# Will this change to a Trainium2 kernel pass its check?

The kernel runs 3 model parts in a row (ditl, mixerb, mamba370) on the 8 cores of one Trainium2 chip. It is written with Tile and Bass and kept as a source tree under src/, which a build step joins into one file. The check builds it, runs it in the instruction-level simulator with the race detector on, and compares the outputs with a reference. The source before the change passes.

## The change

~~~diff
--- a/src/common/memory_map.py
+++ b/src/common/memory_map.py
@@ -76,8 +76,10 @@
     _x = _put(f"x{_i}", [128, 1024], BF16, "boot", "norm1", at=110_208 if _i == 0 else None)
 _put("xh", [128, 4, 1024], BF16, "norm1", "norm1")
 _put("hT", [128, 8, 512], BF16, "norm1", "qkv")
-WORK = _put("qz", [128, 2, 512], BF16, "boot", "attn") - 2048
-_put("kz", [128, 2, 512], BF16, "boot", "attn")
+WORK = _put("qz_b", [128, 2, 256], BF16, "boot", "attn") - 1024
+_put("qz_a", [128, 2, 256], BF16, "boot", "attn")
+for _n in "01":
+    _put("kz_" + _n, [128, 512], BF16, "boot", "attn")
 _put("val", [128, 4, 2, 66], BF16, "boot", "attn")
 for _i in range(2):
     _put(f"probT_{_i}", [128, 4, 256], BF16, "attn", "attn")
--- a/src/ditl/attention.py
+++ b/src/ditl/attention.py
@@ -10,24 +10,26 @@
     sb, pe, act, dve = prog.sb, prog.pe, prog.act, prog.dve
     with prog.section("attention") as sec:
         a = Attention(prog, sec)
-        a.scores(0, 1)
-        v = [qkv.values(prog, sec, j) for j in (0, 1)]
-        a.scores(2, 3)
-        v.append(qkv.values(prog, sec, 2))
+        a.scores(0, 1, 2)
+        v = [qkv.values(prog, sec, 0)]
+        a.scores(3)
         a.rows(0)
-        v.append(qkv.values(prog, sec, 3))
+        v.append(qkv.values(prog, sec, 1))
         a.exponentials(0)
         a.rows(1)
-        rest = mod.rest(prog, sec)
-        a.ready = qkv.copy_values(prog, v[-1])
+        v.append(qkv.values(prog, sec, 2))
+        first = qkv.copy_values(prog, 0, v[1])
         a.exponentials(1)
-        a.scores(4, 5)
-        a.lent = own.turn(prog, sec, a.filled[1])
+        v.append(qkv.values(prog, sec, 3))
+        a.ready = qkv.copy_values(prog, 1, v[3])
+        rest = mod.rest(prog, sec, first)
         a.values(0, rest)
         a.values(1)
         a.scale("b")
+        a.scores(4, 5)
+        a.turn("b")
+        a.lent = own.turn(prog, sec, a.filled[1])
         a.scores(6, 7)
-        a.turn("b")
         for group in (2, 3):
             a.rows(group)
             a.exponentials(group)
@@ -35,22 +37,22 @@
             a.values(group)
         a.scale("a")
         a.turn("a")
-        sec.hold(pe, sb("qz"), sb("kz"), sb("val"), sb("ident"), sb("neg_max"), *prog.both("probT"), *prog.both("mix"))
-        sec.hold(act, sb("qz"), *prog.both("probT"), *prog.banks.pairs)
-        sec.hold(dve, sb("stat2"), sb("neg_max"), *prog.both("mix"), *prog.banks.pairs)
+        sec.hold(pe, sb("qz_b"), sb("qz_a"), *prog.both("kz"), sb("val"), sb("ident"), sb("neg_max"), *prog.both("probT"), *prog.both("mix"))
+        sec.hold(act, sb("qz_b"), sb("qz_a"), *prog.both("probT"), *prog.banks.pairs)
+        sec.hold(dve, sb("stat2"), sb("neg_max"), sb("val"), *prog.both("mix"), *prog.banks.pairs)
 class Attention:
     def __init__(self, prog, sec):
         self.prog, self.sec = prog, sec
         self.max, self.filled, self.exped, self.valued, self.scaled, self.sent = {}, {}, {}, {}, {}, {}
         self.tiles = 0
-    def cols(self, group):
-        return slice(HALF, 2 * HALF) if group < 2 else slice(0, HALF)
+    def queries(self, group):
+        return self.prog.sb("qz_b" if group < 2 else "qz_a")[:, group % 2, :]
     def scores(self, *units):
         prog, nc, sb, pe, dve = self.prog, self.prog.nc, self.prog.sb, self.prog.pe, self.prog.dve
         for u in units:
             (qt, head), out = UNITS[u], prog.banks.f32(S_BANKS[u % 3])
             pe.after(self.max.get(u - 3), self.filled.get((u - 3) // 2), self.lent if u == 6 else None)
-            m = pe.up(nc.tensor.matmul(out, sb("qz")[:, head, qt * 128 : (qt + 1) * 128], sb("kz")[:, head, :], start=True, stop=True))
+            m = pe.up(nc.tensor.matmul(out, self.queries(u // 2)[:, qt % 2 * 128 : (qt % 2 + 1) * 128], sb(f"kz_{head}")[:], start=True, stop=True))
             dve.after(m)
             self.max[u] = dve.up(nc.vector.tensor_reduce(sb("neg_max")[:, u : u + 1], out, X, ALU.max, negate=True))
     def rows(self, group):
@@ -61,7 +63,7 @@
             u = 2 * group + i
             inst = nc.tensor.matmul(bank[at : at + 1, i * 128 : (i + 1) * 128], sb("neg_max")[:, u : u + 1], sb("ident")[:], start=True, stop=True)
         act.after(pe.up(inst))
-        self.filled[group] = act.up(nc.scalar.copy(sb("qz")[at : at + 1, group % 2, self.cols(group)], bank[at : at + 1, 0:HALF]))
+        self.filled[group] = act.up(nc.scalar.copy(self.queries(group)[at : at + 1, :], bank[at : at + 1, 0:HALF]))
     def exponentials(self, group):
         prog, nc, sb, pe, act, head = self.prog, self.prog.nc, self.prog.sb, self.prog.pe, self.prog.act, group % 2
         prob = sb(f"probT_{head}")
@@ -73,7 +75,7 @@
             pe.after(self.exped.get(n - 3))
             for i in range(2):
                 kt = 2 * pair + i
-                inst = nc.tensor.matmul(out[:, i * HALF : (i + 1) * HALF], sb("kz")[:, head, kt * 128 : (kt + 1) * 128], sb("qz")[:, head, self.cols(group)],
+                inst = nc.tensor.matmul(out[:, i * HALF : (i + 1) * HALF], sb(f"kz_{head}")[:, kt * 128 : (kt + 1) * 128], self.queries(group),
                                         start=True, stop=True)
             act.after(pe.up(inst), self.valued.get(group - 2))
             self.exped[n] = act.up(nc.scalar.activation(prob[:, 2 * pair : 2 * pair + 2, :].rearrange("p k q -> p (k q)"), out, ACTF.Exp))
--- a/src/ditl/mod.py
+++ b/src/ditl/mod.py
@@ -2,7 +2,7 @@
 from src.common import idle
 ALU, X = mybir.AluOpType, mybir.AxisListType.X
 BANK, COND_BANK = 6, 4
-REST_BANK = 7
+REST_BANK = 6
 FIRST = {"a": 0, "b": 16}
 def project(prog, sec):
     nc, sb, pe, act = prog.nc, prog.sb, prog.pe, prog.act
@@ -23,8 +23,9 @@
     m = act.up(nc.scalar.copy(mine[:], ps[:, 0 : mine.shape[1]]))
     sec.free(m, mine, prog.banks.pair(BANK // 2))
     idle.table(prog, "exp")
-def rest(prog, sec):
+def rest(prog, sec, free):
     nc, sb = prog.nc, prog.sb
+    prog.pe.after(free)
     w, cond, mine, ps = sb("w_mod_b"), sb("cond"), sb("mod_mine_b"), prog.banks.f32(REST_BANK)
     for g in range(mine.shape[1]):
         inst = nc.tensor.matmul(ps[:, g : g + 1], w[:, g * 128 : (g + 1) * 128], cond[:], start=True, stop=True)
--- a/src/ditl/qkv.py
+++ b/src/ditl/qkv.py
@@ -3,7 +3,7 @@
 from src.ditl.mod import add_up, view
 from src.ditl.config import B_K, B_Q, FT, HALF, QK_SCALE, SCALE1, SHIFT1
 ALU, ACTF = mybir.AluOpType, mybir.ActivationFunctionType
-Q_BANK, K_BANK, V_BANK = 4, 7, 6
+Q_BANK, K_BANK, V_BANKS = 4, 3, (6, 7)
 WARM_BANK = 5
 ON_ACT = (2, 3, 7)
 HEADS = (slice(0, 64), slice(64, 128))
@@ -41,40 +41,46 @@
         place(prog, sec, q, k, mq)
 def place(prog, sec, q, k, ready):
     nc, sb, act, dve = prog.nc, prog.sb, prog.act, prog.dve
-    qz, kz, col, eighth = sb("qz"), sb("kz"), sb("col_a"), sb("b_q8")
+    kz, col, eighth = prog.both("kz"), sb("col_a"), sb("b_q8")
     act.after(act.up(nc.scalar.activation(eighth[:], col[:, B_Q : B_Q + 1], ACTF.Copy, scale=QK_SCALE)), ready)
     dve.after(ready)
-    for head, rows in enumerate(HEADS):
-        m_k = act.up(nc.scalar.activation(kz[rows, head, :], k[rows, :], ACTF.Identity, bias=col[rows, B_K : B_K + 1]))
-        m_q = dve.up(nc.vector.tensor_scalar(qz[rows, head, HALF:], q[rows, HALF:], col[rows, B_Q : B_Q + 1], QK_SCALE, ALU.add, ALU.mult))
+    def query(half, head):
+        rows, cols = HEADS[head], slice(HALF, 2 * HALF) if half == "b" else slice(0, HALF)
+        return act.up(nc.scalar.activation(sb("qz_" + half)[rows, head, :], q[rows, cols], ACTF.Identity, bias=eighth[rows, :], scale=QK_SCALE))
+    low, high = HEADS
+    sec.free(act.up(nc.scalar.activation(kz[0][low, :], k[low, :], ACTF.Identity, bias=col[low, B_K : B_K + 1])), kz[0])
+    m_q = dve.up(nc.vector.tensor_scalar(sb("qz_b")[low, 0, :], q[low, HALF:], col[low, B_Q : B_Q + 1], QK_SCALE, ALU.add, ALU.mult))
+    sec.free(m_q, sb("qz_b"))
+    m_k = dve.up(nc.vector.tensor_scalar(kz[1][high, :], k[high, :], col[high, B_K : B_K + 1], None, ALU.add))
+    sec.free(m_k, kz[1])
+    sec.free(query("b", 1), sb("qz_b"))
     act.after(m_q)
-    for head, rows in enumerate(HEADS):
-        m = act.up(nc.scalar.activation(qz[rows, head, 0:HALF], q[rows, 0:HALF], ACTF.Identity, bias=eighth[rows, :], scale=QK_SCALE))
-    sec.free(m_k, kz, prog.banks.pair(K_BANK // 2))
-    sec.free(m_q, qz)
-    sec.free(m, qz, prog.banks.pair(Q_BANK // 2), eighth)
-    for lane, mark in ((act, m), (dve, m_q)):
-        sec.free(mark, sb("mod"), col)
+    query("a", 0)
+    m = query("a", 1)
+    sec.free(m, sb("qz_a"))
+    sec.hold(dve, prog.banks.pair(K_BANK // 2), col, sb("mod"))
+    sec.hold(act, prog.banks.pair(Q_BANK // 2), prog.banks.pair(K_BANK // 2), eighth, sb("mod"), col)
 def values(prog, sec, j):
     nc, sb, pe = prog.nc, prog.sb, prog.pe
-    hT, out = sb("hT"), prog.banks.f32(V_BANK)[:, j * 128 : (j + 1) * 128]
+    hT, out = sb("hT"), prog.banks.f32(V_BANKS[j // 2])[:, j % 2 * 128 : (j % 2 + 1) * 128]
     nc.tensor.matmul(out, sb("ones_row")[0:1, 0:128], sb("b_v")[:], start=True, stop=False)
     for ft in range(FT):
         inst = nc.tensor.matmul(out, hT[:, ft, j * 128 : (j + 1) * 128], sb("w_v")[:, ft, :], start=False, stop=ft == FT - 1)
     m = pe.up(inst)
-    sec.free(m, hT, sb("w_v"), sb("b_v"), sb("ones_row"), prog.banks.pair(V_BANK // 2))
+    sec.free(m, hT, sb("w_v"), sb("b_v"), sb("ones_row"))
     return m
-def copy_values(prog, ready):
-    dst, src = prog.sb("val")[:, :, :, 0:64], prog.banks.f32(V_BANK).rearrange("p (j h e) -> p j h e", j=4, h=2)
+def copy_values(prog, i, ready):
+    dst, src = prog.sb("val")[:, 2 * i : 2 * i + 2, :, 0:64], prog.banks.f32(V_BANKS[i])[:, 0:256].rearrange("p (j h e) -> p j h e", j=2, h=2)
     prog.dve.after(ready)
     return prog.dve.up(prog.nc.vector.tensor_copy(dst, src))
 def frame(prog):
-    nc, pool, qz, kz, val = prog.nc, prog.pool, prog.sb("qz"), prog.sb("kz"), prog.sb("val")
+    nc, sb, pool, kz, val = prog.nc, prog.sb, prog.pool, prog.both("kz"), prog.sb("val")
     with prog.section("frame") as sec:
         for head, rows in enumerate(reversed(HEADS)):
-            nc.gpsimd.memset(qz[rows, head, :], 0.0)
-            pool.after(pool.up(nc.gpsimd.memset(kz[rows, head, :], 0.0)))
-            nc.gpsimd.memset(kz[rows.start : rows.start + 1, head, :], 1.0)
+            for half in "ba":
+                nc.gpsimd.memset(sb("qz_" + half)[rows, head, :], 0.0)
+            pool.after(pool.up(nc.gpsimd.memset(kz[head][rows, :], 0.0)))
+            nc.gpsimd.memset(kz[head][rows.start : rows.start + 1, :], 1.0)
         m = pool.up(nc.gpsimd.memset(val[:, :, :, 64:65], 1.0))
-        sec.free(m, qz, kz, val)
+        sec.free(m, sb("qz_b"), sb("qz_a"), *kz, val)
 
~~~

## Review

The diff splits tiles qz and kz, moves K_BANK from 7 to 3, and spreads the values over banks 6 and 7. The code around the hunks of src/ditl/qkv.py comes first: which engine writes q and k, which waits does place receive, and which tiles and banks does the section release?

~~~text
$ cat -n src/ditl/qkv.py | sed -n '1,80p'
1	from concourse import mybir
2	from src.common import idle
3	from src.ditl.mod import add_up, view
4	from src.ditl.config import B_K, B_Q, FT, HALF, QK_SCALE, SCALE1, SHIFT1
5	ALU, ACTF = mybir.AluOpType, mybir.ActivationFunctionType
6	Q_BANK, K_BANK, V_BANK = 4, 7, 6
7	WARM_BANK = 5
8	ON_ACT = (2, 3, 7)
9	HEADS = (slice(0, 64), slice(64, 128))
10	def project(prog):
11	    nc, sb, banks = prog.nc, prog.sb, prog.banks
12	    pe, act, dve = prog.pe, prog.act, prog.dve
13	    hT, mod, col = sb("hT"), view(prog), sb("col_a")
14	    with prog.section("qkv") as sec:
15	        ready = add_up(prog, sec, "a")
16	        act.after(ready)
17	        dve.after(ready)
18	        made = []
19	        for ft in range(FT):
20	            src = banks.b16(ft // 2)[:, ft % 2 * 512 : (ft % 2 + 1) * 512]
21	            scale, shift = mod[:, SCALE1, ft : ft + 1], mod[:, SHIFT1, ft : ft + 1]
22	            if ft in ON_ACT:
23	                act.after(made[6] if ft == 7 else None)
24	                made.append(act.up(nc.scalar.activation(hT[:, ft, :], src, ACTF.Identity, bias=shift, scale=scale)))
25	            else:
26	                made.append(dve.up(nc.vector.tensor_scalar(hT[:, ft, :], src, scale, shift, ALU.mult, ALU.add)))
27	        sec.free(made[3], banks.pair(0))
28	        sec.free(made[1], banks.pair(0))
29	        sec.free(made[7], banks.pair(1))
30	        sec.free(made[5], banks.pair(1))
31	        idle.keep_warm(prog, sec, WARM_BANK, 2)
32	        q, k = banks.f32(Q_BANK), banks.f32(K_BANK)
33	        for ft in range(FT):
34	            pe.after(made[ft])
35	            nc.tensor.matmul(k, sb("w_k")[:, ft, :], hT[:, ft, :], start=ft == 0, stop=ft == FT - 1)
36	            inst = nc.tensor.matmul(q, sb("w_q")[:, ft, :], hT[:, ft, :], start=ft == 0, stop=ft == FT - 1)
37	        mq = pe.up(inst)
38	        sec.free(mq, sb("w_q"), sb("w_k"))
39	        for made_last in (made[6], made[7]):
40	            sec.free(made_last, hT)
41	        place(prog, sec, q, k, mq)
42	def place(prog, sec, q, k, ready):
43	    nc, sb, act, dve = prog.nc, prog.sb, prog.act, prog.dve
44	    qz, kz, col, eighth = sb("qz"), sb("kz"), sb("col_a"), sb("b_q8")
45	    act.after(act.up(nc.scalar.activation(eighth[:], col[:, B_Q : B_Q + 1], ACTF.Copy, scale=QK_SCALE)), ready)
46	    dve.after(ready)
47	    for head, rows in enumerate(HEADS):
48	        m_k = act.up(nc.scalar.activation(kz[rows, head, :], k[rows, :], ACTF.Identity, bias=col[rows, B_K : B_K + 1]))
49	        m_q = dve.up(nc.vector.tensor_scalar(qz[rows, head, HALF:], q[rows, HALF:], col[rows, B_Q : B_Q + 1], QK_SCALE, ALU.add, ALU.mult))
50	    act.after(m_q)
51	    for head, rows in enumerate(HEADS):
52	        m = act.up(nc.scalar.activation(qz[rows, head, 0:HALF], q[rows, 0:HALF], ACTF.Identity, bias=eighth[rows, :], scale=QK_SCALE))
53	    sec.free(m_k, kz, prog.banks.pair(K_BANK // 2))
54	    sec.free(m_q, qz)
55	    sec.free(m, qz, prog.banks.pair(Q_BANK // 2), eighth)
56	    for lane, mark in ((act, m), (dve, m_q)):
57	        sec.free(mark, sb("mod"), col)
58	def values(prog, sec, j):
59	    nc, sb, pe = prog.nc, prog.sb, prog.pe
60	    hT, out = sb("hT"), prog.banks.f32(V_BANK)[:, j * 128 : (j + 1) * 128]
61	    nc.tensor.matmul(out, sb("ones_row")[0:1, 0:128], sb("b_v")[:], start=True, stop=False)
62	    for ft in range(FT):
63	        inst = nc.tensor.matmul(out, hT[:, ft, j * 128 : (j + 1) * 128], sb("w_v")[:, ft, :], start=False, stop=ft == FT - 1)
64	    m = pe.up(inst)
65	    sec.free(m, hT, sb("w_v"), sb("b_v"), sb("ones_row"), prog.banks.pair(V_BANK // 2))
66	    return m
67	def copy_values(prog, ready):
68	    dst, src = prog.sb("val")[:, :, :, 0:64], prog.banks.f32(V_BANK).rearrange("p (j h e) -> p j h e", j=4, h=2)
69	    prog.dve.after(ready)
70	    return prog.dve.up(prog.nc.vector.tensor_copy(dst, src))
71	def frame(prog):
72	    nc, pool, qz, kz, val = prog.nc, prog.pool, prog.sb("qz"), prog.sb("kz"), prog.sb("val")
73	    with prog.section("frame") as sec:
74	        for head, rows in enumerate(reversed(HEADS)):
75	            nc.gpsimd.memset(qz[rows, head, :], 0.0)
76	            pool.after(pool.up(nc.gpsimd.memset(kz[rows, head, :], 0.0)))
77	            nc.gpsimd.memset(kz[rows.start : rows.start + 1, head, :], 1.0)
78	        m = pool.up(nc.gpsimd.memset(val[:, :, :, 64:65], 1.0))
79	        sec.free(m, qz, kz, val)
~~~

The lines show act and dve writing hT from banks.b16(ft // 2), so ft 6 and 7 use index 3, while each k matmul at line 35 waits for made[ft]; K_BANK becomes 3 in the diff. Open hazards: k overwriting that source, bank 6 or 7 reuse, split tile waits, memory offsets. Following banks.f32 from line 32: do f32 and b16 with index 3 name the same bank, and does taking one wait?

~~~text
$ cat -n src/common/banks.py | sed -n '1,40p'
1	from concourse import mybir
2	F32, BF16 = mybir.dt.float32, mybir.dt.bfloat16
3	WORDS = 512
4	class Banks:
5	    def __init__(self, nc):
6	        self.pairs = [nc.alloc_psum_tensor(f"pair{i}", [128, 2 * WORDS], F32) for i in range(4)]
7	    def pair(self, i):
8	        return self.pairs[i]
9	    def f32(self, bank):
10	        return self.pairs[bank // 2][:, bank % 2 * WORDS : (bank % 2 + 1) * WORDS]
11	    def b16(self, bank):
12	        return self.f32(bank).bitcast(BF16)
13	    def wide(self, i, cols):
14	        return self.pairs[i][:].rearrange("p (b c) -> p b c", b=2)[:, :, :cols]
~~~

The qkv.py lines show calls to section, free, after and up without their bodies. Which other code in src/ uses banks?

~~~text
$ grep -rnE 'def (section|free|hold|after|up|both|keep_warm|sb|turn)\b|banks\.|BANK\w* *=' src
src/ditl/norm1.py:7:WARM_BANK, COLUMN_BANK = 4, 7
src/ditl/norm1.py:8:BANKS = range(4)
src/ditl/norm1.py:31:                inst = nc.tensor.transpose(prog.banks.b16(ft // 2)[:, c : c + 128], xh[:, j, ft * 128 : (ft + 1) * 128], sb("ident")[:])
src/ditl/norm1.py:38:        sec.free(pe.up(inst), xh, sb("ident"), prog.banks.pair(0), prog.banks.pair(1))
src/ditl/proj.py:9:BANKS = {"b": (0, 1), "a": (4, 5)}
src/ditl/proj.py:10:SUM_BANK, SQUARE_BANK, WARM_BANK = 2, 3, 6
src/ditl/proj.py:37:        out = prog.banks.f32(BANKS[half][i // 4])[:, i % 4 * OWN : (i % 4 + 1) * OWN]
src/ditl/proj.py:41:        out = prog.banks.f32(BANKS[half][b])
src/ditl/proj.py:56:        att = prog.banks.f32(BANKS[half][b])[:, 0:128].rearrange("p (f t) -> p f t", f=4)
src/ditl/proj.py:60:    sec.free(rounded, prog.banks.pair(BANKS[half][0] // 2))
src/ditl/mod.py:4:BANK, COND_BANK = 6, 4
src/ditl/mod.py:5:REST_BANK = 7
src/ditl/mod.py:9:    w, cond, mine, ps = sb("w_mod_a"), sb("cond"), sb("mod_mine_a"), prog.banks.f32(BANK)
src/ditl/mod.py:11:    row, col = sb("cond_in"), prog.banks.f32(COND_BANK)[:, 0:1]
src/ditl/mod.py:16:    sec.free(m, prog.banks.pair(COND_BANK // 2))
src/ditl/mod.py:24:    sec.free(m, mine, prog.banks.pair(BANK // 2))
src/ditl/mod.py:28:    w, cond, mine, ps = sb("w_mod_b"), sb("cond"), sb("mod_mine_b"), prog.banks.f32(REST_BANK)
src/ditl/fold.py:5:BANK = 7
src/ditl/fold.py:20:    w, out, shift = sb("w_up"), prog.banks.f32(BANK)[:, 0:4], sb("shift2")
src/ditl/fold.py:28:    sec.free(m, sb("b_up"), sb("col_a"), prog.banks.pair(BANK // 2))
src/ditl/own.py:5:BANK = 0
src/ditl/own.py:6:def turn(prog, sec, free):
src/ditl/own.py:8:    xo, xoT, bank = sb("xo"), sb("xoT"), prog.banks.b16(BANK)
src/ditl/finish.py:8:BANK, ROW_BANKS = 5, (3, 4)
src/ditl/finish.py:12:    out = prog.banks.f32(BANK)[:, 0 : FT * OWN]
src/ditl/finish.py:18:        sec.free(m, prog.banks.pair(BANK // 2))
src/ditl/attention.py:7:S_BANKS, ST_BANKS, O_BANKS = (0, 1, 2), (3, 4, 5), (6, 7)
src/ditl/attention.py:39:        sec.hold(act, sb("qz"), *prog.both("probT"), *prog.banks.pairs)
src/ditl/attention.py:40:        sec.hold(dve, sb("stat2"), sb("neg_max"), *prog.both("mix"), *prog.banks.pairs)
src/ditl/attention.py:51:            (qt, head), out = UNITS[u], prog.banks.f32(S_BANKS[u % 3])
src/ditl/attention.py:58:        at, bank = ROW_AT[group % 2], prog.banks.f32(S_BANKS[(2 * group + 1) % 3])
src/ditl/attention.py:72:            out = prog.banks.f32(ST_BANKS[n % 3])
src/ditl/attention.py:86:            out = prog.banks.f32(O_BANKS[i])[:, head * 66 : head * 66 + 65]
src/ditl/attention.py:94:            out = prog.banks.f32(O_BANKS[i])[:, 0:132].rearrange("p (h e) -> p h e", h=2)
src/ditl/attention.py:99:    def turn(self, half):
src/ditl/attention.py:103:            out = prog.banks.b16(O_BANKS[i])[:, 2 * TURN_AT : 2 * TURN_AT + 128]
src/ditl/ffn.py:8:def both(prog, half):
src/ditl/ffn.py:11:def up(prog, half):
src/ditl/qkv.py:6:Q_BANK, K_BANK, V_BANK = 4, 7, 6
src/ditl/qkv.py:7:WARM_BANK = 5
(131 lines in all)
~~~

Both accessors take the same pair slice, so b16(3) and f32(3) are the same bytes, with no wait in either. The grep points to norm1.py:31, the writer of b16(ft // 2). What does that transpose place in bank 3, and does anything there empty it again before the k matmuls?

~~~text
$ cat -n src/ditl/norm1.py | sed -n '1,60p'
1	from concourse import mybir
2	from src.common import consts, idle
3	from src.common.norms import inverse_root, root_and_shift, stats_from
4	from src.ditl.config import EPS, FT, MEAN, RSTD, SHIFT, VAR
5	ALU, ACTF = mybir.AluOpType, mybir.ActivationFunctionType
6	ON_ACT = (0, 1)
7	WARM_BANK, COLUMN_BANK = 4, 7
8	BANKS = range(4)
9	def normalize(prog):
10	    nc, sb, pe, act, dve = prog.nc, prog.sb, prog.pe, prog.act, prog.dve
11	    xh, st = sb("xh"), sb("stat1")
12	    x, s = [sb(f"x{j}") for j in range(4)], [st[:, j, :] for j in range(4)]
13	    with prog.section("norm1") as sec:
14	        normed = {}
15	        for j in range(4):
16	            m = stats_from(prog, [x[j][:, 0:512], x[j][:, 512:1024]], s[j])
17	            if j in ON_ACT:
18	                act.after(root_and_shift(prog, s[j], EPS))
19	                normed[j] = act.up(nc.scalar.activation(xh[:, j, :], x[j][:], ACTF.Identity, bias=s[j][:, SHIFT : SHIFT + 1], scale=s[j][:, RSTD : RSTD + 1]))
20	            else:
21	                normed[j] = inverse_root(prog, s[j][:, RSTD : RSTD + 1], s[j][:, VAR : VAR + 1], EPS, m)
22	        for j in (2, 3):
23	            dve.after(normed[j])
24	            normed[j] = dve.up(nc.vector.tensor_scalar(xh[:, j, :], x[j][:], s[j][:, MEAN : MEAN + 1], s[j][:, RSTD : RSTD + 1], ALU.subtract, ALU.mult))
25	        idle.keep_warm(prog, sec, WARM_BANK, 6)
26	        for j in range(4):
27	            sec.free(normed[j], x[j])
28	            pe.after(normed[j])
29	            for ft in range(FT):
30	                c = (ft % 2) * 512 + j * 128
31	                inst = nc.tensor.transpose(prog.banks.b16(ft // 2)[:, c : c + 128], xh[:, j, ft * 128 : (ft + 1) * 128], sb("ident")[:])
32	            if j == 0:
33	                idle.keep_warm(prog, sec, WARM_BANK, 3)
34	            if j == 1:
35	                consts.turn_columns(prog, sec, "a", COLUMN_BANK)
36	        sec.hold(dve, st, *x)
37	        sec.hold(act, st, sb("eps"))
38	        sec.free(pe.up(inst), xh, sb("ident"), prog.banks.pair(0), prog.banks.pair(1))
~~~

The methods named at qkv.py:14, 27 and 34 are still unopened. Where are section, free, hold, after, up, both and keep_warm defined in src/?

~~~text
$ grep -rnE 'def (section|free|hold|after|up|both|keep_warm|sb|turn|copy_values|values)\(' src
src/ditl/own.py:6:def turn(prog, sec, free):
src/ditl/attention.py:80:    def values(self, group, *free):
src/ditl/attention.py:99:    def turn(self, half):
src/ditl/ffn.py:8:def both(prog, half):
src/ditl/ffn.py:11:def up(prog, half):
src/ditl/qkv.py:58:def values(prog, sec, j):
src/ditl/qkv.py:67:def copy_values(prog, ready):
src/mixerb/channel_mix.py:11:    def up(m):
src/common/idle.py:4:def keep_warm(prog, sec, bank, n):
src/common/lanes.py:6:    def up(self, inst):
src/common/lanes.py:10:    def after(self, *marks):
src/common/lanes.py:23:    def free(self, mark, *tensors):
src/common/lanes.py:25:    def hold(self, lane, *tensors):
src/common/program.py:20:    def section(self, name):
src/common/program.py:25:    def both(self, name):
src/common/program.py:27:    def sb(self, name):
src/mamba370/mixing.py:19:def values(prog, *ready):
src/mamba370/out.py:41:def turn(prog, sec, half, y2, ready):
~~~

Line 31 fills b16(3) with the transposes of ft 6 and 7, the very source that qkv.py:20 reads through ft // 2; norm1.py:38 frees xh, ident and pairs 0 and 1, and nothing in the norm1 lines reads bank 3 out. The grep points to src/common/lanes.py:6-25. Does after wait on more than its given mark, and does free impose a wait inside the section?

~~~text
$ cat -n src/common/lanes.py | sed -n '1,45p'
1	ENGINES = ("pe", "act", "dve", "pool")
2	class Lane:
3	    def __init__(self, tc, name, engine):
4	        self.name, self.eng, self.n = name, engine, 0
5	        self.sem = tc.alloc_semaphore("lane_" + name)
6	    def up(self, inst):
7	        inst.then_inc(self.sem, 1)
8	        self.n += 1
9	        return (self, self.n)
10	    def after(self, *marks):
11	        for m in marks:
12	            if m is not None:
13	                self.eng.wait_ge(m[0].sem, m[1])
14	class Section:
15	    def __init__(self, prog, name):
16	        self.prog, self.name, self.done, self.held = prog, name, {}, []
17	    def __enter__(self):
18	        for lane in self.prog.lanes:
19	            lane.n = 0
20	        self.guard = self.prog.tc.tile_critical(name=self.name, done=self.done)
21	        self.guard.__enter__()
22	        return self
23	    def free(self, mark, *tensors):
24	        self.done.setdefault((mark[0].sem, mark[1]), []).extend(t[:] for t in tensors)
25	    def hold(self, lane, *tensors):
26	        self.held.append((lane, tensors))
27	    def loaded(self, sem, count, *tensors):
28	        self.done.setdefault((sem, count), []).extend(t[:] for t in tensors)
29	    def __exit__(self, kind, value, trace):
30	        if kind is None:
31	            for lane, tensors in [h for h in self.held if h[0].n]:
32	                self.free((lane, lane.n), *tensors)
33	            for lane in self.prog.lanes:
34	                if lane.n:
35	                    self.done.setdefault((lane.sem, lane.n), [])
36	        return self.guard.__exit__(kind, value, trace)
37	def make_lanes(tc):
38	    nc = tc.nc
39	    return [Lane(tc, n, e) for n, e in zip(ENGINES, (nc.tensor, nc.scalar, nc.vector, nc.gpsimd))]
~~~

The grep also points to src/common/program.py:20-27, which holds section, both and sb; qkv.py:11-14 uses sb and section. Does entering a section or fetching a tile make the engines track or order accesses by themselves?

~~~text
$ cat -n src/common/program.py | sed -n '1,50p'
1	from concourse import mybir
2	from src.common.arena import Arena
3	from src.common.banks import Banks
4	from src.common.consts import EPSILONS
5	from src.common.exchange import Exchange
6	from src.common.lanes import Section, make_lanes
7	from src.common.stream import Stream
8	F32, BF16 = mybir.dt.float32, mybir.dt.bfloat16
9	class Program:
10	    def __init__(self, tc, ins, outs):
11	        self.tc, self.nc, self.ins, self.outs = tc, tc.nc, ins, outs
12	        self.lanes, self.rank = make_lanes(tc), {}
13	        self.pe, self.act, self.dve, self.pool = self.lanes
14	        self.arena = Arena(tc.nc)
15	        self.banks = Banks(tc.nc)
16	        self.stream = Stream(self)
17	        self.exchange = Exchange(self)
18	    def read_rank(self, queue):
19	        self.rank[queue] = {"sp": self.nc.sync, "pool": self.nc.gpsimd}[queue].partition_id()
20	    def section(self, name):
21	        return Section(self, name)
22	    def eps(self, value, n=128):
23	        i = EPSILONS.index(value)
24	        return self.arena["eps"][0:n, i : i + 1]
25	    def both(self, name):
26	        return [self.arena[name + half] for half in ("_0", "_1")]
27	    def sb(self, name):
28	        return self.arena[name]
~~~

The diff also replaces qz and kz in the memory map and sets WORK to the value of qz_b's _put less 1024, where before it was that of qz's _put less 2048. What does _put return, and do the split tiles and WORK keep their addresses?

~~~text
$ cat -n src/common/memory_map.py | sed -n '1,80p'
1	from concourse import mybir
2	ORDER = (
3	    "boot", "mod", "norm1", "qkv", "attn", "proj", "ffn", "fin",
4	    "tok0", "chan0", "sum0", "tok1", "chan1", "sum1",
5	    "min", "mixing", "mout", "msum", "end",
6	)
7	PHASE = {name: i for i, name in enumerate(ORDER)}
8	F32, BF16 = mybir.dt.float32, mybir.dt.bfloat16
9	SLAB = 212_000
10	BUFFERS = {}
11	_at = {"next": 0}
12	def _put(name, shape, dtype, born, dies, at=None):
13	    size = 4 if dtype == F32 else 2
14	    for d in shape[1:]:
15	        size *= d
16	    off = _at["next"] if at is None else at
17	    BUFFERS[name] = (off, shape, dtype, PHASE[born], PHASE[dies])
18	    _at["next"] = off + size + -size % 32
19	    return _at["next"]
20	_put("ident", [128, 128], BF16, "boot", "end", at=0)
21	_put("zeros", [128, 512], BF16, "boot", "end")
22	_put("steps", [128, 256], BF16, "boot", "end")
23	_put("mask", [128, 128], BF16, "boot", "end")
24	_put("ones", [128, 128], BF16, "boot", "end")
25	_put("td_own", [128, 2, 3, 32], BF16, "boot", "sum1")
26	_put("b_td_own", [1, 2, 32], BF16, "boot", "sum1")
27	_put("b_v", [1, 128], BF16, "boot", "qkv")
28	_put("one", [1, 1], F32, "boot", "end")
29	_put("rms_mine", [128, 32], F32, "sum1", "min")
30	_put("rate", [128, 4], F32, "sum1", "mixing")
31	_put("ones_row", [1, 512], BF16, "boot", "end")
32	_put("vec_a", [14, 128], BF16, "boot", "attn")
33	_put("vec_m", [48, 128], BF16, "boot", "mod")
34	_put("vec_b", [74, 128], BF16, "boot", "attn")
35	_put("col_a", [128, 14], F32, "boot", "end")
36	_put("col_m", [128, 48], F32, "boot", "qkv")
37	_put("col_b", [128, 74], F32, "boot", "end")
38	_put("eps", [128, 2], F32, "boot", "end")
39	_put("power", [128, 2], F32, "boot", "end")
40	_put("heads", [128, 12], BF16, "boot", "end")
41	_put("cond_in", [1, 128], BF16, "boot", "mod")
42	_put("cond", [128, 1], BF16, "mod", "mod")
43	_put("mod_mine_a", [128, 16], F32, "mod", "mod")
44	_put("mod_mine_b", [128, 32], F32, "mod", "mod")
45	_put("mod", [128, 48], F32, "norm1", "end")
46	_put("stat1", [128, 4, 20], F32, "norm1", "norm1")
47	_put("gated", [128, 8], F32, "norm1", "end")
48	_put("shift2", [128, 8], BF16, "proj", "proj")
49	_put("b_up", [128, 4], F32, "proj", "ffn")
50	_put("cen", [128, 8, 32], F32, "proj", "end")
51	_put("sq", [128, 8, 32], BF16, "proj", "end")
52	_put("root_b", [128, 32], F32, "proj", "end")
53	_put("root_a", [128, 32], F32, "proj", "end")
54	_put("stat2", [128, 4], F32, "attn", "attn")
55	_put("neg_max", [128, 8], BF16, "attn", "attn")
56	_put("b_q8", [128, 1], F32, "qkv", "qkv")
57	_put("w_mod_a", [128, 2048], BF16, "boot", "mod", at=11_776)
58	_put("w_mod_b", [128, 4096], BF16, "boot", "mod")
59	_put("w_q", [128, 8, 128], BF16, "boot", "qkv")
60	_put("w_k", [128, 8, 128], BF16, "boot", "qkv")
61	_put("w_v", [128, 8, 128], BF16, "boot", "qkv")
62	_put("w_o", [128, 8, 1024], BF16, "boot", "proj")
63	_put("w_up", [128, 8, 512], BF16, "boot", "ffn")
64	for _n in "01":
65	    _put("w_dn_" + _n, [128, 2, 1024], BF16, "boot", "sum0")
66	for _i in range(2):
67	    _put(f"g_t{_i}", [128, 768], BF16, "boot", "sum1")
68	    _put(f"b_t{_i}", [128, 768], BF16, "boot", "sum1")
69	    _put(f"tu{_i}", [128, 2, 384], BF16, "boot", "sum1")
70	    _put(f"td{_i}", [128, 3, 256], BF16, "boot", "sum1")
71	    _put(f"cu{_i}", [128, 6, 384], BF16, "boot", "sum1")
72	    _put(f"cd{_i}", [128, 3, 768], BF16, "boot", "sum1")
73	_put("w_in", [128, 8, 772], BF16, "boot", "min")
74	_put("w_om", [128, 2, 1024], BF16, "boot", "mout")
75	for _i in range(4):
76	    _x = _put(f"x{_i}", [128, 1024], BF16, "boot", "norm1", at=110_208 if _i == 0 else None)
77	_put("xh", [128, 4, 1024], BF16, "norm1", "norm1")
78	_put("hT", [128, 8, 512], BF16, "norm1", "qkv")
79	WORK = _put("qz", [128, 2, 512], BF16, "boot", "attn") - 2048
80	_put("kz", [128, 2, 512], BF16, "boot", "attn")
~~~

The diff reorders the attention section and moves rest from bank 7 to bank 6. From the hunks of src/ditl/attention.py: which waits order the score, row and exponential banks?

~~~text
$ cat -n src/ditl/attention.py | sed -n '1,80p'
1	from concourse import mybir
2	from src.ditl import mod, own, qkv
3	from src.ditl.config import HALF, ROW_AT
4	ALU, ACTF = mybir.AluOpType, mybir.ActivationFunctionType
5	X = mybir.AxisListType.X
6	UNITS = [(qt, head) for half in (1, 0) for head in (0, 1) for qt in (2 * half, 2 * half + 1)]
7	S_BANKS, ST_BANKS, O_BANKS = (0, 1, 2), (3, 4, 5), (6, 7)
8	TURN_AT = 256
9	def attend(prog):
10	    sb, pe, act, dve = prog.sb, prog.pe, prog.act, prog.dve
11	    with prog.section("attention") as sec:
12	        a = Attention(prog, sec)
13	        a.scores(0, 1)
14	        v = [qkv.values(prog, sec, j) for j in (0, 1)]
15	        a.scores(2, 3)
16	        v.append(qkv.values(prog, sec, 2))
17	        a.rows(0)
18	        v.append(qkv.values(prog, sec, 3))
19	        a.exponentials(0)
20	        a.rows(1)
21	        rest = mod.rest(prog, sec)
22	        a.ready = qkv.copy_values(prog, v[-1])
23	        a.exponentials(1)
24	        a.scores(4, 5)
25	        a.lent = own.turn(prog, sec, a.filled[1])
26	        a.values(0, rest)
27	        a.values(1)
28	        a.scale("b")
29	        a.scores(6, 7)
30	        a.turn("b")
31	        for group in (2, 3):
32	            a.rows(group)
33	            a.exponentials(group)
34	        for group in (2, 3):
35	            a.values(group)
36	        a.scale("a")
37	        a.turn("a")
38	        sec.hold(pe, sb("qz"), sb("kz"), sb("val"), sb("ident"), sb("neg_max"), *prog.both("probT"), *prog.both("mix"))
39	        sec.hold(act, sb("qz"), *prog.both("probT"), *prog.banks.pairs)
40	        sec.hold(dve, sb("stat2"), sb("neg_max"), *prog.both("mix"), *prog.banks.pairs)
41	class Attention:
42	    def __init__(self, prog, sec):
43	        self.prog, self.sec = prog, sec
44	        self.max, self.filled, self.exped, self.valued, self.scaled, self.sent = {}, {}, {}, {}, {}, {}
45	        self.tiles = 0
46	    def cols(self, group):
47	        return slice(HALF, 2 * HALF) if group < 2 else slice(0, HALF)
48	    def scores(self, *units):
49	        prog, nc, sb, pe, dve = self.prog, self.prog.nc, self.prog.sb, self.prog.pe, self.prog.dve
50	        for u in units:
51	            (qt, head), out = UNITS[u], prog.banks.f32(S_BANKS[u % 3])
52	            pe.after(self.max.get(u - 3), self.filled.get((u - 3) // 2), self.lent if u == 6 else None)
53	            m = pe.up(nc.tensor.matmul(out, sb("qz")[:, head, qt * 128 : (qt + 1) * 128], sb("kz")[:, head, :], start=True, stop=True))
54	            dve.after(m)
55	            self.max[u] = dve.up(nc.vector.tensor_reduce(sb("neg_max")[:, u : u + 1], out, X, ALU.max, negate=True))
56	    def rows(self, group):
57	        prog, nc, sb, pe, act = self.prog, self.prog.nc, self.prog.sb, self.prog.pe, self.prog.act
58	        at, bank = ROW_AT[group % 2], prog.banks.f32(S_BANKS[(2 * group + 1) % 3])
59	        pe.after(self.max[2 * group + 1])
60	        for i in range(2):
61	            u = 2 * group + i
62	            inst = nc.tensor.matmul(bank[at : at + 1, i * 128 : (i + 1) * 128], sb("neg_max")[:, u : u + 1], sb("ident")[:], start=True, stop=True)
63	        act.after(pe.up(inst))
64	        self.filled[group] = act.up(nc.scalar.copy(sb("qz")[at : at + 1, group % 2, self.cols(group)], bank[at : at + 1, 0:HALF]))
65	    def exponentials(self, group):
66	        prog, nc, sb, pe, act, head = self.prog, self.prog.nc, self.prog.sb, self.prog.pe, self.prog.act, group % 2
67	        prob = sb(f"probT_{head}")
68	        pe.after(self.filled[group])
69	        for pair in range(2):
70	            n = self.tiles
71	            self.tiles += 1
72	            out = prog.banks.f32(ST_BANKS[n % 3])
73	            pe.after(self.exped.get(n - 3))
74	            for i in range(2):
75	                kt = 2 * pair + i
76	                inst = nc.tensor.matmul(out[:, i * HALF : (i + 1) * HALF], sb("kz")[:, head, kt * 128 : (kt + 1) * 128], sb("qz")[:, head, self.cols(group)],
77	                                        start=True, stop=True)
78	            act.after(pe.up(inst), self.valued.get(group - 2))
79	            self.exped[n] = act.up(nc.scalar.activation(prob[:, 2 * pair : 2 * pair + 2, :].rearrange("p k q -> p (k q)"), out, ACTF.Exp))
80	    def values(self, group, *free):
~~~

The lines answer: after waits only for its given marks, free only adds to the done table given to the section's guard, sb is a plain lookup, and _put returns the next offset, so WORK stays at the start of the qz bytes. The race on bank 3 is still open on one point. Following idle from qkv.py:31: does keep_warm, which stands ahead of the k matmuls, make pe wait for made[6] or made[7]?

~~~text
$ cat -n src/common/idle.py | sed -n '1,30p'
1	SETS = {"silu": "silu_and_others", "exp": "natural_log_exp_and_others", "gelu": "gelu_apprx_tanh_and_others"}
2	def table(prog, name):
3	    prog.nc.scalar.preload_act_table_set(SETS[name])
4	def keep_warm(prog, sec, bank, n):
5	    for _ in range(n):
6	        inst = prog.nc.tensor.matmul(prog.banks.f32(bank), prog.sb("zeros")[:, 0:128], prog.sb("zeros")[:], start=True, stop=True)
7	    sec.free(prog.pe.up(inst), prog.sb("zeros"), prog.banks.pair(bank // 2))
~~~

The attention lines printed so far end at values; rows waits on max and scores on max and filled, while the waits on banks 6 and 7 were not shown. Reading on in the same file: which marks do values, scale and turn take, and do they order rest and the copies against bank 6 and 7?

~~~text
$ cat -n src/ditl/attention.py | sed -n '80,115p'
80	    def values(self, group, *free):
81	        prog, nc, sb, pe, head = self.prog, self.prog.nc, self.prog.sb, self.prog.pe, group % 2
82	        prob = sb(f"probT_{head}")
83	        pe.after(self.exped[2 * group + 1], self.ready, *free)
84	        for i in range(2):
85	            pe.after(self.sent.get(i) if group == 2 else None)
86	            out = prog.banks.f32(O_BANKS[i])[:, head * 66 : head * 66 + 65]
87	            for kt in range(4):
88	                inst = nc.tensor.matmul(out, prob[:, kt, i * 128 : (i + 1) * 128], sb("val")[:, kt, head, 0:65], start=kt == 0, stop=kt == 3)
89	        self.valued[group] = pe.up(inst)
90	    def scale(self, half):
91	        prog, nc, sb, dve = self.prog, self.prog.nc, self.prog.sb, self.prog.dve
92	        dve.after(self.valued[1 if half == "b" else 3])
93	        for i in range(2):
94	            out = prog.banks.f32(O_BANKS[i])[:, 0:132].rearrange("p (h e) -> p h e", h=2)
95	            inv = sb("stat2")[:, 2 * i : 2 * i + 2]
96	            dve.after(dve.up(nc.vector.reciprocal(inv, out[:, :, 64])))
97	            self.scaled[i] = dve.up(nc.vector.tensor_tensor(sb(f"mix_{i}")[:].rearrange("p (h e) -> p h e", h=2), out[:, :, 0:64],
98	                                                            inv.unsqueeze(2).to_broadcast([128, 2, 64]), ALU.mult))
99	    def turn(self, half):
100	        prog, nc, sb, pe, dve = self.prog, self.prog.nc, self.prog.sb, self.prog.pe, self.prog.dve
101	        dest = sb("mixT_" + half)
102	        for i in range(2):
103	            out = prog.banks.b16(O_BANKS[i])[:, 2 * TURN_AT : 2 * TURN_AT + 128]
104	            pe.after(self.scaled[i])
105	            dve.after(pe.up(nc.tensor.transpose(out, sb(f"mix_{i}")[:], sb("ident")[:])))
106	            self.sent[i] = dve.up(nc.vector.tensor_copy(dest[:, 4 * i : 4 * i + 4, :].rearrange("p r t -> p (r t)"), out))
107	        self.sec.free(self.sent[1], dest)
~~~

The program.py lines show no tracking of accesses in section or sb. The diff moves own.turn after the values of groups 0 and 1 and after a.turn of half b. From its definition at own.py:6: what does it wait for, and could its queue order block the scores of unit 6?

~~~text
$ cat -n src/ditl/own.py | sed -n '1,30p'
1	from concourse import mybir
2	from src.ditl.mod import view
3	from src.ditl.config import B_DN, FT, GATE2, SHIFT2
4	ALU = mybir.AluOpType
5	BANK = 0
6	def turn(prog, sec, free):
7	    nc, sb, pe, act = prog.nc, prog.sb, prog.pe, prog.act
8	    xo, xoT, bank = sb("xo"), sb("xoT"), prog.banks.b16(BANK)
9	    pe.after(free)
10	    for ft in range(FT):
11	        inst = nc.tensor.transpose(bank[:, ft * 64 : (ft + 1) * 64], xo[:, ft * 128 : (ft + 1) * 128], sb("ident")[0:64, 0:64])
12	    m = pe.up(inst)
13	    sec.free(m, xo)
14	    act.after(m)
15	    copied = act.up(nc.scalar.copy(xoT[:].rearrange("p f t -> p (f t)"), bank[:, 0:512]))
16	    sec.free(copied, xoT)
17	    return copied
18	def biases(prog):
19	    nc, sb, pool = prog.nc, prog.sb, prog.pool
20	    mod, col, gated = view(prog), sb("col_a"), sb("gated")
21	    with prog.section("own_biases") as sec:
22	        nc.gpsimd.tensor_copy(sb("shift2")[:], mod[:, SHIFT2, :])
23	        m = pool.up(nc.gpsimd.tensor_tensor(gated[:], mod[:, GATE2, :], col[:, B_DN : B_DN + 8], ALU.mult))
24	        sec.free(m, sb("mod"), col, gated, sb("shift2"))
~~~

The own.py lines show pe in turn waiting only for the mark passed in, here a.filled[1], set by rows(1) before it, so no cycle appears for scores of unit 6. idle.py:4-7 shows keep_warm without any wait, and attention.py:83 orders the values after ready and rest. The first k matmul into bank 3 therefore stays without a wait for made[6] and made[7]. Does the check report that race?

## Verdict

1. The change moves K_BANK from 7 to 3, splits qz and kz, and spreads the values over banks 6 and 7.
2. norm1.py:29-31 puts the transposes of ft 6 and 7 in b16(3). qkv.py:20 reads them there, ft 6 on dve (line 26), ft 7 on act (line 24). banks.py:9-12 makes f32(3) and b16(3) the same bytes.
3. Before, k went to bank 7, apart from sources 0 to 3. Now the first k matmul (qkv.py:34-35, start=True, whole bank) waits for made[0]. idle.py:4-7 adds no wait, lanes.py:10-13 waits only for given marks, and free (lanes.py:23-24) only adds to the done table. Nothing orders pe's write with the reads behind made[6] and made[7]; it may overwrite the source.
4. Bank 6: rest waits for the first copy, and attention.py:83 orders values after ready and rest. Closed.
5. own.turn (own.py:9) waits for filled[1], set earlier; the scores of unit 3 wait for max[0], those of unit 4 for max[1] and filled[0] (attention.py:52). No cycle found in these lines.
6. Memory: by memory_map.py:12-19 the two query tiles of 1024 bytes and two key tiles of 1024 fill the old 4096 bytes, and WORK keeps its value. Closed.
7. Open: per-tile releases across section exits, and the reader of rest's output, were not opened; they weigh little. The race of step 3 weighs most, and should fire.

Forecast: data race.

## The check

~~~text
tile_stack_ditl_mixerb_mamba370.py: 49 modules, 1914 lines
E   concourse.bass_interp.WorkerRaceCondition: Worker process crashed during simulation: 1 (exit code 1), 2 (exit code 1), 3 (exit code 1), 4 (exit code 1), 5 (exit code 1), 6 (exit code 1), 7 (exit code 1), 8 (exit code 1)
E   Worker 1 raised bass_rust.PsumBankConflict: PSUM bank conflict (core 0): DVE READ(pair1) and the earlier PE WRITE(pair1) both use PSUM bank 3, partitions 0-31, and nothing orders them: the earlier instruction is PE instruction #65 and engine DVE is only synchronized with PE instructions through #60. Two engines may not access one 2048-byte PSUM bank within the same 32-partition quadrant at the same time, reads included and whether or not their bytes overlap (here partitions 0-127 on PE and 0-127 on DVE): the bank is one single-ported RAM per partition and the hardware does not arbitrate. On trn2 the NEFF runs to completion and NRT reports TRAINIUM_NC_ERROR_TYPE_PSUM_COLLISION (NRT_EXEC_COMPLETED_WITH_ERR, code 1004), a colliding read can return corrupted data and a colliding Activation or DVE write is mostly dropped; measured for every pairing of a PE write, an Activation read or write and a DVE read or write in one block, clean across quadrants and across banks. Order the two with a semaphore wait, or put them on different banks. (neuron-cc's scheduler fences such pairs, in a pa
E   Prior Instruction I-545 :  PE Matmult wait:S[lane_dve]>=20 out=[dt.float32@pair1_set+512:[[1024, 128], [1, 512]]] in=[dt.bfloat16@timed_kernel/hT_159_set+512:[[4096, 128], [1, 512]], dt.bfloat16@timed_kernel/w_k_134_set+128:[[1024, 128], [1, 128]]] start_tensor_calc=False stop_tensor_calc=False tile_size=(128, 128) tile_position=(0, 0)  layer=timed_kernel
E   Current Instruction I-536 : DVE TensorScalarPtr out=[dt.bfloat16@timed_kernel/hT_159_set+3072:[[4096, 128], [1, 512]]] in=[dt.bfloat16@pair1_set+1024:[[2048, 128], [1, 512]], dt.float32@timed_kernel/mod_119_set+14:[[48, 128], [1, 1]], dt.float32@timed_kernel/mod_119_set+6:[[48, 128], [1, 1]]] op0=AluOpType.mult reverse0=False op1=AluOpType.add reverse1=False apply_transpose=False is_tensor_scalar_addr=False is_scalar_tensor_tensor=False is_tensor_tensor_scan=False negate_second_output=False  update:S[lane_dve]++1 layer=timed_kernel
E   Prior WRITE AP: PhysicalAccessPattern(ap=[[1024, 128], [1, 512]], offset=512, dtype=dt.float32, dynamic_ap_info=None, memref='pair1', memsetref='pair1_set', shape_register=None, bass_ap=None)
E   Current READ AP: PhysicalAccessPattern(ap=[[2048, 128], [1, 512]], offset=1024, dtype=dt.bfloat16, dynamic_ap_info=None, memref='pair1', memsetref='pair1_set', shape_register=None, bass_ap=None)
E   Prior Instruction Traceback:
E     File "test_sim_stack_ditl_mixerb_mamba370.py", line 1161, in test_tile_stack_ditl_mixerb_mamba370
E       _rtest()
E     File "test_sim_stack_ditl_mixerb_mamba370.py", line 867, in test_tile_stack_ditl_mixerb_mamba370
E       _ret = tile_stack_ditl_mixerb_mamba370_kernel(tc, ins, outs)
E     File "src/main.py:8, in tile_stack_ditl_mixerb_mamba370_kernel
E       schedule__run(tc, ins, outs)
E     File "src/schedule.py:26, in schedule__run
E       ditl_plan__begin(prog)
E     File "src/ditl/plan.py:10, in ditl_plan__begin
E       ditl_qkv__project(prog)
E     File "src/ditl/qkv.py:35, in ditl_qkv__project
E       nc.tensor.matmul(k, sb("w_k")[:, ft, :], hT[:, ft, :], start=ft == 0, stop=ft == ditl_config__FT - 1)
E   Current Instruction Traceback:
E     File "test_sim_stack_ditl_mixerb_mamba370.py", line 1161, in test_tile_stack_ditl_mixerb_mamba370
E       _rtest()
E     File "test_sim_stack_ditl_mixerb_mamba370.py", line 867, in test_tile_stack_ditl_mixerb_mamba370
E       _ret = tile_stack_ditl_mixerb_mamba370_kernel(tc, ins, outs)
E     File "src/main.py:8, in tile_stack_ditl_mixerb_mamba370_kernel
E       schedule__run(tc, ins, outs)
E     File "src/schedule.py:26, in schedule__run
E       ditl_plan__begin(prog)
E     File "src/ditl/plan.py:10, in ditl_plan__begin
E       ditl_qkv__project(prog)
E     File "src/ditl/qkv.py:26, in ditl_qkv__project
E       made.append(dve.up(nc.vector.tensor_scalar(hT[:, ft, :], src, scale, shift, ditl_qkv__ALU.mult, ditl_qkv__ALU.add)))
E   (The other workers' errors are in this exception's `raised`, and on stderr.)
1 failed
~~~

## Finding the cause

The check named a bank conflict of pe and dve on PSUM bank 3, from qkv.py:35 and line 26, as traced. A patch of K_BANK has to look at the other users of its new bank. Which lines of the changed src/ name the split tiles, K_BANK, WORK, WARM_BANK, REST_BANK or the rest call?

~~~text
$ grep -rnE '"qz|"kz|K_BANK|WORK|WARM_BANK|REST_BANK|\brest\b' src
src/ditl/norm1.py:7:WARM_BANK, COLUMN_BANK = 4, 7
src/ditl/norm1.py:25:        idle.keep_warm(prog, sec, WARM_BANK, 6)
src/ditl/norm1.py:33:                idle.keep_warm(prog, sec, WARM_BANK, 3)
src/ditl/proj.py:10:SUM_BANK, SQUARE_BANK, WARM_BANK = 2, 3, 6
src/ditl/proj.py:16:        idle.keep_warm(prog, sec, WARM_BANK, 1)
src/ditl/proj.py:28:        idle.keep_warm(prog, sec, WARM_BANK, 2)
src/ditl/proj.py:30:        idle.keep_warm(prog, sec, WARM_BANK, 6)
src/ditl/mod.py:5:REST_BANK = 6
src/ditl/mod.py:26:def rest(prog, sec, free):
src/ditl/mod.py:29:    w, cond, mine, ps = sb("w_mod_b"), sb("cond"), sb("mod_mine_b"), prog.banks.f32(REST_BANK)
src/ditl/attention.py:25:        rest = mod.rest(prog, sec, first)
src/ditl/attention.py:26:        a.values(0, rest)
src/ditl/attention.py:40:        sec.hold(pe, sb("qz_b"), sb("qz_a"), *prog.both("kz"), sb("val"), sb("ident"), sb("neg_max"), *prog.both("probT"), *prog.both("mix"))
src/ditl/attention.py:41:        sec.hold(act, sb("qz_b"), sb("qz_a"), *prog.both("probT"), *prog.banks.pairs)
src/ditl/attention.py:49:        return self.prog.sb("qz_b" if group < 2 else "qz_a")[:, group % 2, :]
src/ditl/attention.py:55:            m = pe.up(nc.tensor.matmul(out, self.queries(u // 2)[:, qt % 2 * 128 : (qt % 2 + 1) * 128], sb(f"kz_{head}")[:], start=True, stop=True))
src/ditl/attention.py:78:                inst = nc.tensor.matmul(out[:, i * HALF : (i + 1) * HALF], sb(f"kz_{head}")[:, kt * 128 : (kt + 1) * 128], self.queries(group),
src/ditl/loads.py:19:def rest(prog):
src/ditl/qkv.py:6:Q_BANK, K_BANK, V_BANKS = 4, 3, (6, 7)
src/ditl/qkv.py:7:WARM_BANK = 5
src/ditl/qkv.py:31:        idle.keep_warm(prog, sec, WARM_BANK, 2)
src/ditl/qkv.py:32:        q, k = banks.f32(Q_BANK), banks.f32(K_BANK)
src/ditl/qkv.py:44:    kz, col, eighth = prog.both("kz"), sb("col_a"), sb("b_q8")
src/ditl/qkv.py:49:        return act.up(nc.scalar.activation(sb("qz_" + half)[rows, head, :], q[rows, cols], ACTF.Identity, bias=eighth[rows, :], scale=QK_SCALE))
src/ditl/qkv.py:52:    m_q = dve.up(nc.vector.tensor_scalar(sb("qz_b")[low, 0, :], q[low, HALF:], col[low, B_Q : B_Q + 1], QK_SCALE, ALU.add, ALU.mult))
src/ditl/qkv.py:53:    sec.free(m_q, sb("qz_b"))
src/ditl/qkv.py:56:    sec.free(query("b", 1), sb("qz_b"))
src/ditl/qkv.py:60:    sec.free(m, sb("qz_a"))
src/ditl/qkv.py:61:    sec.hold(dve, prog.banks.pair(K_BANK // 2), col, sb("mod"))
src/ditl/qkv.py:62:    sec.hold(act, prog.banks.pair(Q_BANK // 2), prog.banks.pair(K_BANK // 2), eighth, sb("mod"), col)
src/ditl/qkv.py:77:    nc, sb, pool, kz, val = prog.nc, prog.sb, prog.pool, prog.both("kz"), prog.sb("val")
src/ditl/qkv.py:81:                nc.gpsimd.memset(sb("qz_" + half)[rows, head, :], 0.0)
src/ditl/qkv.py:85:        sec.free(m, sb("qz_b"), sb("qz_a"), *kz, val)
src/mixerb/sums.py:6:from src.mixerb.config import B_DN, FT, OWN, ROW_BANKS, SUM_BANK, WARM_BANK
src/mixerb/sums.py:20:            idle.keep_warm(prog, sec, WARM_BANK, 2)
src/mixerb/sums.py:23:            idle.keep_warm(prog, sec, WARM_BANK, 2)
src/mixerb/config.py:12:FOLD_BANKS, WARM_BANK = (0, 2), 4
src/schedule.py:65:    prog.stream.run("loads_ditl", ditl_loads.rest(prog), after=prog.sb("mod_all_a"))
src/common/memory_map.py:79:WORK = _put("qz_b", [128, 2, 256], BF16, "boot", "attn") - 1024
src/common/memory_map.py:80:_put("qz_a", [128, 2, 256], BF16, "boot", "attn")
(49 lines in all)
~~~

The trace left the reader of rest's output open; the diff places rest in bank 6 behind the first copy of the values. Which engine empties that bank, and with which mark returned, in the changed src/ditl/mod.py?

~~~text
$ cat -n src/ditl/mod.py | sed -n '1,65p'
1	from concourse import mybir
2	from src.common import idle
3	ALU, X = mybir.AluOpType, mybir.AxisListType.X
4	BANK, COND_BANK = 6, 4
5	REST_BANK = 6
6	FIRST = {"a": 0, "b": 16}
7	def project(prog, sec):
8	    nc, sb, pe, act = prog.nc, prog.sb, prog.pe, prog.act
9	    w, cond, mine, ps = sb("w_mod_a"), sb("cond"), sb("mod_mine_a"), prog.banks.f32(BANK)
10	    idle.table(prog, "silu")
11	    row, col = sb("cond_in"), prog.banks.f32(COND_BANK)[:, 0:1]
12	    m = pe.up(nc.tensor.matmul(col, row[:], sb("ones_row")[0:1, 0:1], start=True, stop=True))
13	    sec.free(m, row, sb("ones_row"))
14	    act.after(m)
15	    m = act.up(nc.scalar.activation(cond[:], col, mybir.ActivationFunctionType.Silu))
16	    sec.free(m, prog.banks.pair(COND_BANK // 2))
17	    pe.after(m)
18	    for g in range(mine.shape[1]):
19	        inst = nc.tensor.matmul(ps[:, g : g + 1], w[:, g * 128 : (g + 1) * 128], cond[:], start=True, stop=True)
20	    m = pe.up(inst)
21	    sec.free(m, w, cond)
22	    act.after(m)
23	    m = act.up(nc.scalar.copy(mine[:], ps[:, 0 : mine.shape[1]]))
24	    sec.free(m, mine, prog.banks.pair(BANK // 2))
25	    idle.table(prog, "exp")
26	def rest(prog, sec, free):
27	    nc, sb = prog.nc, prog.sb
28	    prog.pe.after(free)
29	    w, cond, mine, ps = sb("w_mod_b"), sb("cond"), sb("mod_mine_b"), prog.banks.f32(REST_BANK)
30	    for g in range(mine.shape[1]):
31	        inst = nc.tensor.matmul(ps[:, g : g + 1], w[:, g * 128 : (g + 1) * 128], cond[:], start=True, stop=True)
32	    m = prog.pe.up(inst)
33	    sec.free(m, w, cond)
34	    prog.act.after(m)
35	    m = prog.act.up(nc.scalar.copy(mine[:], ps[:, 0 : mine.shape[1]]))
36	    sec.free(m, mine)
37	    return m
38	def add_up(prog, sec, part):
39	    nc, sb, dve = prog.nc, prog.sb, prog.dve
40	    every, first = sb("mod_all_" + part), FIRST[part]
41	    out = sb("mod")[:, first : first + every.shape[2]]
42	    dve.after(dve.up(nc.vector.tensor_reduce(out, every[:].rearrange("p r g -> p g r"), X, ALU.add)))
43	    m = dve.up(nc.vector.tensor_tensor(out, out, sb("col_m")[:, first : first + every.shape[2]], ALU.add))
44	    sec.free(m, every, sb("col_m"), sb("mod"))
45	    return m
46	def first(prog):
47	    with prog.section("mod_a") as sec:
48	        project(prog, sec)
49	def add_rest(prog):
50	    with prog.section("mod_sum") as sec:
51	        add_up(prog, sec, "b")
52	def add_ones(prog):
53	    nc, col, pool = prog.nc, prog.sb("col_m"), prog.pool
54	    with prog.section("mod_ones") as sec:
55	        for c in (1, 4):
56	            m = pool.up(nc.gpsimd.tensor_scalar(col[:, 8 * c : 8 * c + 8], col[:, 8 * c : 8 * c + 8], 1.0, None, ALU.add))
57	        sec.free(m, col)
58	def view(prog):
59	    return prog.sb("mod")[:].rearrange("p (c t) -> p c t", c=6)
~~~

Bank 5 shares pair 2 with Q_BANK 4, so the release lines of place would list one pair twice for act. How does tile_critical take its done table?

~~~text
$ grep -rnE 'def tile_critical|\bdone\b' lib/concourse/tile.py
(library or docs, not printed)
~~~

The mod.py lines 26-37 answer the question left open: rest waits for the first copy, act empties bank 6 and returns its mark, which the values of group 0 wait for. The grep shows bank 5 in the qkv section only as WARM_BANK of pe matmuls, ahead of k on the same engine. The grep in lib/concourse/tile.py did not show how done is taken, so the patch lists pair 2 once for act. Does bank 5 cure the conflict?

The message names a DVE read and an earlier PE write of PSUM bank 3. norm1.py:31 leaves the transposes of ft 6 and 7 in b16(3), and qkv.py:26 has dve read ft 6 there for hT. The change set K_BANK to 3 (qkv.py:6). The first k matmul at qkv.py:35 waits in this section only for made[0] and may overwrite the bank before the reads of ft 6 and 7; pe.after(made[6]) and pe.after(made[7]) stand later in the pe order, so nothing orders the pair. Bank 5 holds only the keep_warm output in this section, written by pe before k. It lies in pair 2 beside q, so pairs 1 and 3 stay free of k, as suits the earlier scores and values.

~~~diff
--- a/src/ditl/qkv.py
+++ b/src/ditl/qkv.py
@@ -3,7 +3,7 @@
 from src.ditl.mod import add_up, view
 from src.ditl.config import B_K, B_Q, FT, HALF, QK_SCALE, SCALE1, SHIFT1
 ALU, ACTF = mybir.AluOpType, mybir.ActivationFunctionType
-Q_BANK, K_BANK, V_BANKS = 4, 3, (6, 7)
+Q_BANK, K_BANK, V_BANKS = 4, 5, (6, 7)
 WARM_BANK = 5
 ON_ACT = (2, 3, 7)
 HEADS = (slice(0, 64), slice(64, 128))
@@ -59,7 +59,7 @@
     m = query("a", 1)
     sec.free(m, sb("qz_a"))
     sec.hold(dve, prog.banks.pair(K_BANK // 2), col, sb("mod"))
-    sec.hold(act, prog.banks.pair(Q_BANK // 2), prog.banks.pair(K_BANK // 2), eighth, sb("mod"), col)
+    sec.hold(act, prog.banks.pair(Q_BANK // 2), eighth, sb("mod"), col)
 def values(prog, sec, j):
     nc, sb, pe = prog.nc, prog.sb, prog.pe
     hT, out = sb("hT"), prog.banks.f32(V_BANKS[j // 2])[:, j % 2 * 128 : (j % 2 + 1) * 128]
~~~

The check likely passes: the k matmuls write bank 5, which no other engine reads before them in this section, and act and dve read different 32-partition quadrants of it. The remaining doubt is the release of the split tiles at the section exits.

~~~text
tile_stack_ditl_mixerb_mamba370.py: 49 modules, 1914 lines
Relative error of output 0 in the simulator: 2.399e-03
Relative error of output 1 in the simulator: 4.913e-03
Relative error of output 2 in the simulator: 6.450e-03
1 passed
~~~

The fix was run again with one part left out at a time (lines of the changed kernel):
- src/ditl/qkv.py:6: needed; without it: E   concourse.bass_interp.WorkerRaceCondition: Worker process crashed during simulation: 1 (exit code 1), 2 (exit code 1), 3 (exit code 1), 4 (exit code 1), 6 (exit code 1), 7 (exit code 1), 8 (exit c
- src/ditl/qkv.py:62: not needed, the check passes without it.

What is left of the fix, which passes:

~~~diff
--- a/src/ditl/qkv.py
+++ b/src/ditl/qkv.py
@@ -3,7 +3,7 @@
 from src.ditl.mod import add_up, view
 from src.ditl.config import B_K, B_Q, FT, HALF, QK_SCALE, SCALE1, SHIFT1
 ALU, ACTF = mybir.AluOpType, mybir.ActivationFunctionType
-Q_BANK, K_BANK, V_BANKS = 4, 3, (6, 7)
+Q_BANK, K_BANK, V_BANKS = 4, 5, (6, 7)
 WARM_BANK = 5
 ON_ACT = (2, 3, 7)
 HEADS = (slice(0, 64), slice(64, 128))
~~~

## Why

In src/ditl/norm1.py:31 the transposes of ft 6 and 7 go to b16(3), and src/ditl/qkv.py:24 and 26 read them there to fill hT. The change moved K_BANK to 3, so k, through f32(3), took the same bytes of pair1. The k matmul of each ft (qkv.py:35) waits in this section only for made up to that ft, so the early ones are unordered with the reads of ft 6 and 7. The check reported the k matmul of ft 1 against the DVE read of ft 6, a PSUM bank conflict on bank 3. With K_BANK at 5 the check passed; with that line left out of the patch, a WorkerRaceCondition came back. The edit of line 62 proved unnecessary. In these runs, k matmuls paced by per-ft marks failed in a bank still holding hT sources, and held in banks 7 and 5, which held none.

Read before the verdict: src/ditl/qkv.py:1-80, src/common/banks.py:1-40, src/ditl/norm1.py:1-60, src/common/lanes.py:1-45, src/common/program.py:1-50, src/common/memory_map.py:1-80, src/ditl/attention.py:1-80, src/common/idle.py:1-30, src/ditl/attention.py:80-115, src/ditl/own.py:1-30.
